# Will this change to a Trainium2 kernel pass its check?

The kernel runs 3 model parts in a row (sana, mpt1b, qwenmoe) on the 8 cores of one Trainium2 chip. It is written with Tile and Bass and kept as a source tree under src/, which a build step joins into one file. The check builds it, runs it in the instruction-level simulator with the race detector on, and compares the outputs with a reference. The source before the change passes.

## The change

~~~diff
--- a/src/mpt1b/order.py
+++ b/src/mpt1b/order.py
@@ -27,13 +27,13 @@
         C[t] = columns.centred(e, m, 3 + t, m.x2[:, t, :], y)
     send = lambda t: x2.__setitem__(t, columns.send(e, c, m, 3 + t, m.x2T[t], C[t]))
     residual(0)
+    send(0)
     mixed(2)
-    send(0)
     residual(1)
     k.gw_up = prepare.fold(e, m, "up", [Gm])
-    send(1)
-    return x2, residual, send
-def mlp_tiles(k, x2, residual, send):
+    residual(2, lambda: send(1))
+    return x2, send
+def mlp_tiles(k, x2, send):
     e, c, m, q, gw = k.e, k.c, k.m, k.q, k.gw_up
     for i in range(4, 8):
         prepare.load_down(e, m, k.ins, i, [])
@@ -41,12 +41,12 @@
     def hidden(t, *calls):
         e.nc.scalar.preload_act_table_set(k.ROOTS)
         k.H.append(up.hidden(e, c, m, t, x2[t], gw, columns.merged(e, c, m, 3 + t, x2[t]), calls))
-    hidden(0, lambda: residual(2))
+    hidden(0, lambda: send(2))
     for i in range(4):
         qprep.load_keys(e, q, k.ins, i, [])
     qprep.load_query(e, q, k.ins, [])
     qprep.load_weights(e, q, k.ins, [])
-    hidden(1, lambda: send(2))
+    hidden(1)
     keys = lambda *parts: [k.keys.append(qprep.turn_keys(e, c, q, i)) for i in parts]
     part = down.parts(e, m, 0, up.turned(e, c, m, 0, k.H[0]), [[], [], [lambda: keys(0, 1)], [lambda: keys(2, 3)]])
     hidden(2, lambda: keys(4, 5, 6, 7))
--- a/src/mpt1b/plan.py
+++ b/src/mpt1b/plan.py
@@ -6,7 +6,7 @@
     def __init__(self, e, small, mine):
         a, self.mine = e.arena, mine
         self.w_qkv = a.place("mw_qkv", "M", 0, [P, KT, 3 * COLS], BF, 0, 3)
-        self.w_o = a.place("mw_o", "M", 24576, [P, KT, COLS], BF, 0, 4)
+        self.w_o = a.place("mw_o", "M", 24576, [P, KT, COLS], BF, 0, 3)
         self.w_up = a.place("mw_up", "D", 20736, [P, KT, HIDDEN], BF, 1, 5)
         self.w_down = a.place("mw_down", "E", 0, [P, HT, D], BF, 3, 6)
         self.xT = [a.place(f"mxT{t}", "XT", 4608 * (5 + t), [P, KT, P], BF, 3, 3) for t in range(TILES)]
--- a/src/qwenmoe/plan.py
+++ b/src/qwenmoe/plan.py
@@ -7,7 +7,7 @@
         self.keys = a.place("qkeys", "W", 0, [P, PAIRS, 2, P], BF, 4, 6)
         self.w_q = a.place("qw_q", "W", 16384, [P, KT, COLS], BF, 4, 6)
         self.w_kv = a.place("qw_kv", "M", 0, [P, KT, 2, COLS], BF, 4, 6)
-        self.vals = a.place("qvals", "M", 16384, [P, PAIRS, 2, P], BF, 6, 6)
+        self.vals = a.place("qvals", "M", 16384, [P, PAIRS, 2, P], BF, 4, 6)
         self.w_o = a.place("qw_o", "D", 0, [P, KT, COLS], BF, 4, 6)
         s = Shelf(a, "W", 28160)
         self.b3 = s.put("qb3", [B, 3 * COLS], BF, 4, 6)
~~~

## Review

The diff reorders send and residual in src/mpt1b/order.py and shortens the life of mw_o while vals begins earlier. This look reads the whole of src/mpt1b/order.py around both hunks: what do residual, mixed and send run, and in which order?

~~~text
$ cat -n src/mpt1b/order.py | sed -n '1,70p'
1	from src.mpt1b import columns, down, mix, oproj, prepare, qkv, scores, up
2	from src.qwenmoe import prepare as qprep
3	def attention(k, x):
4	    e, c, m = k.e, k.c, k.m
5	    Gm = prepare.make_G(e, m, k.more, "mpt1b_g_m", [m.G_read])
6	    for i in range(8, 16, 2):
7	        prepare.load_up(e, m, k.ins, i, i + 2, [x[2]])
8	    load = lambda i, mark: prepare.load_down(e, m, k.ins, i, [*k.free_sana, mark])
9	    QK, T, S, X, here, M, C, x2 = {}, {}, {}, {}, {}, {}, {}, {}
10	    def scored(t):
11	        T[t] = qkv.turned(e, c, m, t, QK[t])
12	        S[t] = [scores.scores(e, m, t, h, [T[t], k.alibi]) for h in range(2)]
13	    def mixed(t):
14	        X[t] = [scores.turned(e, c, m, t, h, S[t][h]) for h in range(2)]
15	        here[t] = mix.mixed(e, c, m, t, X[t])
16	    M[0] = columns.merged(e, c, m, 0, x[0])
17	    for t in range(3):
18	        QK[t] = qkv.queries_keys(e, c, m, t, x[t], k.gw_qkv, M[t], [lambda: scored(t - 1)] if t else [])
19	        if t < 2:
20	            M[t + 1] = columns.merged(e, c, m, t + 1, x[t + 1])
21	        qkv.values(e, m, t, M[t], [lambda: mixed(t - 1)] if t else [])
22	        if t:
23	            load(2 * t - 2, here[t - 1]), load(2 * t - 1, here[t - 1])
24	    scored(2)
25	    def residual(t, *calls):
26	        y = oproj.residual(e, m, t, k.p.y0[:, t + 1, 0:256], here[t], calls)
27	        C[t] = columns.centred(e, m, 3 + t, m.x2[:, t, :], y)
28	    send = lambda t: x2.__setitem__(t, columns.send(e, c, m, 3 + t, m.x2T[t], C[t]))
29	    residual(0)
30	    mixed(2)
31	    send(0)
32	    residual(1)
33	    k.gw_up = prepare.fold(e, m, "up", [Gm])
34	    send(1)
35	    return x2, residual, send
36	def mlp_tiles(k, x2, residual, send):
37	    e, c, m, q, gw = k.e, k.c, k.m, k.q, k.gw_up
38	    for i in range(4, 8):
39	        prepare.load_down(e, m, k.ins, i, [])
40	    k.H, k.keys = [], []
41	    def hidden(t, *calls):
42	        e.nc.scalar.preload_act_table_set(k.ROOTS)
43	        k.H.append(up.hidden(e, c, m, t, x2[t], gw, columns.merged(e, c, m, 3 + t, x2[t]), calls))
44	    hidden(0, lambda: residual(2))
45	    for i in range(4):
46	        qprep.load_keys(e, q, k.ins, i, [])
47	    qprep.load_query(e, q, k.ins, [])
48	    qprep.load_weights(e, q, k.ins, [])
49	    hidden(1, lambda: send(2))
50	    keys = lambda *parts: [k.keys.append(qprep.turn_keys(e, c, q, i)) for i in parts]
51	    part = down.parts(e, m, 0, up.turned(e, c, m, 0, k.H[0]), [[], [], [lambda: keys(0, 1)], [lambda: keys(2, 3)]])
52	    hidden(2, lambda: keys(4, 5, 6, 7))
53	    k.read = [e.pe.at()]
54	    return down.summed(e, c, m, 0, part)
55	def home(k, t, y):
56	    k.y1[t // 2].send(k.m.y1_all[t][:], k.m.y1[:, t, :], [y])
57	def last(k, t, here):
58	    home(k, t, down.summed(k.e, k.c, k.m, t, here))
~~~

The lines show that residual(2) runs oproj.residual from inside hidden(0) in the old code, and that residual(2, lambda: send(1)) passes a call into oproj.residual in the new. From line 26, this look reads src/mpt1b/oproj.py: where does oproj.residual run the calls, and what does it read and write?

~~~text
$ cat -n src/mpt1b/oproj.py | sed -n '1,40p'
1	from src.common.consts import ALU
2	from src.common.project import project
3	from src.common.ticks import wait
4	from src.mpt1b.config import ROWS
5	def residual(e, m, t, y0, arrived, meanwhile=()):
6	    nc, v = e.nc, e.nc.vector
7	    e.stream.wait(nc.tensor, "m_o")
8	    wait(nc.tensor, arrived)
9	    bank = e.acc.take(nc.tensor)
10	    out = bank.f32[:, 0:256]
11	    last = project(nc.tensor, out, lambda k: m.mixT[t][:, k, :], lambda k: m.w_o[:, k, :], ROWS, (), meanwhile)
12	    wait(v, (e.pe, e.pe.mark(last)))
13	    k = e.dve.mark(v.tensor_tensor(out=m.x2[:, t, :], in0=out, in1=y0, op=ALU.add))
14	    bank.free = ((e.dve, k),)
15	    return e.dve, k
~~~

The lines of src/mpt1b/order.py leave open who unpacks the tuple that attention returns and who places lives by phase number. From the names in the diff, this look greps callers and arena phases: where are attention, mlp_tiles and the arena steps set?

~~~text
$ grep -rnE 'mlp_tiles|\.attention\(|arena\.(step|phase|open|close|enter|begin|end|next)|def place|Arena\(' src
src/mpt1b/order.py:36:def mlp_tiles(k, x2, residual, send):
src/schedule.py:42:        self.x2 = mpt1b.attention(self, sana.tail(self, sana.attention(self)))
src/schedule.py:44:        y = mpt1b.mlp_tiles(self, *self.x2)
src/common/arena.py:20:    def place(self, name, region, offset, shape, dtype, first, last):
src/common/env.py:10:        self.arena = Arena(self.nc, es)
src/build.py:181:    def place(name):
~~~

Line 11 of src/mpt1b/oproj.py hands the calls to project while one bank of e.acc is held, and the grep put attention and mlp_tiles at src/schedule.py lines 42 and 44, where self.x2 is unpacked. This look reads that file: which steps lie between phases, and when are the tiles of phases 3 and 4 placed or released?

~~~text
$ cat -n src/schedule.py | sed -n '36,96p'
36	        mprep.small_loads(e, self.m, ins, here)
37	        prepare.small_loads(e, p, ins, here)
38	        mprep.load_attention(e, self.m, ins, "qk", [])
39	        prepare.clear(e, p)
40	        mprep.start(e, self.m)
41	    def first(self):
42	        self.x2 = mpt1b.attention(self, sana.tail(self, sana.attention(self)))
43	    def second(self):
44	        y = mpt1b.mlp_tiles(self, *self.x2)
45	        self.tokens = tokens.handed_over(self.e, self.c, self.q, self.m.y1, y)
46	        mpt1b.home(self, 0, y)
47	        self.y0.finish()
48	    def third(self):
49	        e, c, m, q = self.e, self.c, self.m, self.q
50	        qprep.load_values(e, q, self.ins, [self.tokens])
51	        qprep.load_out(e, q, self.ins, [])
52	        e.nc.scalar.preload_act_table_set(self.ROOTS)
53	        s, h = qwenmoe.Steps(self, self.tokens), up.turned(e, c, m, 1, self.H[1])
54	        here = down.parts(e, m, 1, h, [[], [s.project], [], [s.query, s.score]])
55	        h = up.turned(e, c, m, 2, self.H[2])
56	        self.part = down.parts(e, m, 2, h, [[s.soften], [s.weigh], [s.mix, lambda: mpt1b.last(self, 1, here)], []])
57	        self.y2.send(q.y2_all[:], q.y2[:], [oproj.output(e, c, q, s.here)])
58	        self.y1[0].finish()
59	    def fourth(self):
60	        mpt1b.last(self, 2, self.part)
61	        self.y2.finish()
62	        self.y1[1].finish()
63	        self.e.exchange.finish()
64	def store_y0(tc, k, out):
65	    y0, q = out[:, :].rearrange("(t p) d -> p t d", p=128), tc.nc.sync
66	    with tc.If(q.partition_id() == 0):
67	        for r in range(8):
68	            part = k.y0.buf[r - 1, :, :].rearrange("p (t n) -> p t n", t=4) if r else k.p.y0[:]
69	            q.dma_start(out=y0[:, :, 256 * r:256 * r + 256], in_=part[:, :, 0:256])
70	            q.dma_start(out=y0[:, :, 2048 + 24 * r:2072 + 24 * r], in_=part[:, :, 256:280])
71	def section(tc, k, name, body):
72	    nc, done, end, loads = tc.nc, {}, tc.alloc_semaphore(f"end_{name}"), tc.alloc_semaphore(f"loads_{name}")
73	    with tc.tile_critical(name=name, done=done):
74	        block = nc.cur_bb.bb
75	        first = len(block.instructions)
76	        body()
77	        touched = {True: set(), False: set()}
78	        for i in block.instructions[first:]:
79	            touched[i.engine == nc.sync.engine] |= {a.bass_ap.tensor.name for a in (*i.ins, *i.outs) if getattr(a, "bass_ap", None) is not None}
80	        for engine in (nc.tensor, nc.scalar, nc.vector):
81	            engine.drain().then_inc(end, 1)
82	        nc.gpsimd.nop().then_inc(end, 1)
83	        nc.sync.drain().then_inc(loads, 1)
84	        done[end, 4] = k.e.memory(touched[False])
85	        done[loads, 1] = k.e.memory(touched[True] - touched[False])
86	def run(tc, ins, outs):
87	    q = tc.nc.sync
88	    with ExitStack() as es:
89	        k = Stack(tc, es, ins)
90	        with tc.tile_critical(name="first", no_gpsimd_drain=True):
91	            k.start()
92	            k.first()
93	        section(tc, k, "second", k.second)
94	        y1 = lambda q, t: q.dma_start(out=outs[1][128 * t:128 * t + 128, :].rearrange("p (r n) -> p r n", r=8), in_=k.m.y1_all[t][:])
95	        section(tc, k, "third", k.third)
96	        tc.no_sync_barrier()
~~~

Lines 41 to 55 show attention in first, mlp_tiles in second and load_values in third; the lines do not show when tiles of phases 3 and 4 are released. The hit at src/common/arena.py line 20 leads here: what decides the waits between a tile of M and its successor, first and last phases, and does overlap raise an error?

~~~text
$ cat -n src/common/arena.py | sed -n '1,60p'
1	from concourse import mybir
2	REGIONS = {}
3	_top = 0
4	for _name, _bytes in (
5	    ("XT", 8 * 4608),
6	    ("D", 57984),
7	    ("W", 30240),
8	    ("M", 32768),
9	    ("E", 32768),
10	    ("S", 22112),
11	):
12	    REGIONS[_name] = (_top, _bytes)
13	    _top += _bytes
14	class Arena:
15	    def __init__(self, nc, es):
16	        self.nc, self.placed, self.made = nc, [], []
17	        self.base = -(-nc.sbuf_base // 32) * 32
18	        assert self.base + _top <= nc.sbuf_usable_end, (self.base, _top)
19	        es.enter_context(nc.sbuf_tensor("arena", [128, self.base + _top - nc.sbuf_base], mybir.dt.uint8))
20	    def place(self, name, region, offset, shape, dtype, first, last):
21	        size = mybir.dt.size(dtype)
22	        for n in shape[1:]:
23	            size *= n
24	        start, room = REGIONS[region]
25	        assert offset % 32 == 0 and offset + size <= room, (name, offset, size, room)
26	        lo, hi = start + offset, start + offset + size
27	        for other, a, b, f, l in self.placed:
28	            assert hi <= a or b <= lo or last < f or l < first, f"{name} and {other} share bytes"
29	        self.placed.append((name, lo, hi, first, last))
30	        self.made.append(self.nc.alloc_sbuf_tensor_at(name, list(shape), dtype, offset=self.base + lo))
31	        return self.made[-1]
32	class Shelf:
33	    def __init__(self, arena, region, offset=0):
34	        self.arena, self.region, self.offset = arena, region, offset
35	    def put(self, name, shape, dtype, first, last):
36	        t = self.arena.place(name, self.region, self.offset, shape, dtype, first, last)
37	        size = mybir.dt.size(dtype)
38	        for n in shape[1:]:
39	            size *= n
40	        self.offset += -(-size // 32) * 32
41	        return t
~~~

Lines 20 to 31 of src/common/arena.py show that place asserts on byte overlap with overlapping first and last, and no wait is made there. qvals from phase 4 could now collide with a tile of M that lives past phase 3. Which tiles lie in M or share a Shelf there, with which offsets, phases and sizes?

~~~text
$ grep -rnE '"M"|^(KT|PAIRS|COLS|P|ROWS|B|HIDDEN|TILES|HT|CHUNK)\b.*=|m\.w_o|q\.vals|m_o\b|q_v|mixT' src
src/mpt1b/mix.py:16:    return e.exchange.send(f"mmix{t}", [(m.mixT[t][:], m.mine[slot][:], "repeat", "R p j t -> S p (R j) t")], slot, [(e.act, k)])
src/mpt1b/config.py:2:COLS, HIDDEN, HT = 256, 1024, 8
src/mpt1b/config.py:5:ROWS = [128] * KT
src/mpt1b/plan.py:8:        self.w_qkv = a.place("mw_qkv", "M", 0, [P, KT, 3 * COLS], BF, 0, 3)
src/mpt1b/plan.py:9:        self.w_o = a.place("mw_o", "M", 24576, [P, KT, COLS], BF, 0, 4)
src/mpt1b/plan.py:14:        self.mixT = [a.place(f"mmixT{t}", "XT", 4608 * (1 + t), [P, KT, P], BF, 3, 3 + t // 2) for t in range(TILES)]
src/mpt1b/prepare.py:16:    e.stream.put("m_o", [rows_of(m.w_o[:], I["mpt1b_w_o"])], after)
src/mpt1b/oproj.py:7:    e.stream.wait(nc.tensor, "m_o")
src/mpt1b/oproj.py:11:    last = project(nc.tensor, out, lambda k: m.mixT[t][:, k, :], lambda k: m.w_o[:, k, :], ROWS, (), meanwhile)
src/qwenmoe/tokens.py:33:    e.stream.wait(pe, "q_q", "q_k", "q_v")
src/qwenmoe/mix.py:5:    e.stream.wait(pe, "q_vals")
src/qwenmoe/mix.py:14:                last = pe.matmul(mo[:, h, b:b + 1], q.vals[:, 2 * b + h, j, :], q.pT[:, j, h, b:b + 1], start=False,
src/qwenmoe/mix.py:19:    return e.exchange.send("qmix", [(q.mixT[:], q.mix[:], "repeat", "R p j b -> S p (R j) b")], e.exchange.slot(), [(e.dve, k)])
src/qwenmoe/config.py:2:PAIRS = 2 * B
src/qwenmoe/config.py:3:COLS = 256
src/qwenmoe/plan.py:9:        self.w_kv = a.place("qw_kv", "M", 0, [P, KT, 2, COLS], BF, 4, 6)
src/qwenmoe/plan.py:10:        self.vals = a.place("qvals", "M", 16384, [P, PAIRS, 2, P], BF, 6, 6)
src/qwenmoe/plan.py:19:        self.mixT = s.put("qmixT", [P, KT, B], BF, 4, 6)
src/qwenmoe/prepare.py:20:    e.stream.put("q_vals", [cache(q.vals[:], I["qwenmoe_v_past"][:, :, :, :])], after)
src/qwenmoe/oproj.py:11:        pe.matmul(out, q.mixT[:, k, :], q.w_o[:, k, :], start=k == 0, stop=False, skip_group_check=True)
src/sana/config.py:4:COLS = MAIN + REST
src/sana/config.py:5:ROWS = [128] * 16 + [96] * 2
src/common/arena.py:8:    ("M", 32768),
src/common/consts.py:5:P = 128
~~~

The result shows in M mw_qkv from 0, mw_o from 24576 (16 x 256 x 2 bytes if KT is 16, a value not printed), qw_kv and qvals; of the place calls with another region name only that of mmixT, in XT, is printed. Hazards: qvals against mw_o, x2T bytes written before the mmix2 exchange, exchange slots, accumulator banks. From the plan hunk: where do x2T and its neighbours in XT lie, and until when?

~~~text
$ cat -n src/mpt1b/plan.py | sed -n '1,60p'
1	from src.common.arena import Shelf
2	from src.common.consts import BF, F32, P
3	from src.mpt1b.config import COLS, D, HIDDEN, HT, KT, T, TILES
4	LAST = (3, 3, 3, 4, 4, 5)
5	class Plan:
6	    def __init__(self, e, small, mine):
7	        a, self.mine = e.arena, mine
8	        self.w_qkv = a.place("mw_qkv", "M", 0, [P, KT, 3 * COLS], BF, 0, 3)
9	        self.w_o = a.place("mw_o", "M", 24576, [P, KT, COLS], BF, 0, 4)
10	        self.w_up = a.place("mw_up", "D", 20736, [P, KT, HIDDEN], BF, 1, 5)
11	        self.w_down = a.place("mw_down", "E", 0, [P, HT, D], BF, 3, 6)
12	        self.xT = [a.place(f"mxT{t}", "XT", 4608 * (5 + t), [P, KT, P], BF, 3, 3) for t in range(TILES)]
13	        self.x2T = [a.place(f"mx2T{t}", "XT", 4608 * (5 + t), [P, KT, P], BF, 4, 4 + t // 2) for t in range(TILES)]
14	        self.mixT = [a.place(f"mmixT{t}", "XT", 4608 * (1 + t), [P, KT, P], BF, 3, 3 + t // 2) for t in range(TILES)]
15	        self.got = [a.place(f"mgot{t}", "XT", 4608 * (1 + t), [P, 8, COLS], BF, 4 + t // 2, 5 + t) for t in range(TILES)]
16	        self.y1_all = [a.place(f"y1_all{t}", "XT", 4608 * i, [P, 8, COLS], BF, 5 + t, 6 + t // 2) for t, i in enumerate((5, 1, 7))]
17	        self.part = [a.place(f"mpart{i}", "XT", 4608 * 4 * i, [P, D], BF, 4, 6) for i in range(2)]
18	        s, end = Shelf(a, "D", 8192), Shelf(a, "D", 53504)
19	        self.qkN = [s.put(f"mqkN{i}", [P, 2 * COLS], BF, 3, 3) for i in range(2)]
20	        self.vN = s.put("mvN", [P, TILES, COLS], BF, 3, 3)
21	        self.qkT = s.put("mqkT", [P, 4, T], BF, 3, 3)
22	        self.s = [s.put(f"ms{h}", [P, T], F32, 3, 3) for h in range(2)]
23	        self.p = [s.put(f"mp{h}", [P, T], BF, 3, 3) for h in range(2)]
24	        self.bias = end.put("mbias", [P, 2, T], F32, 1, 3)
25	        self.pT = [x.put(f"mpT{h}", [P, T], BF, 3, 3) for h, x in enumerate((s, end))]
26	        self.gap, self.hide = (a.place(f"m{n}", "D", 8192 + at, [P, w], F32, 1, 1) for n, at, w in (("gap", 0, T), ("hide", 1536, P)))
27	        s = Shelf(a, "D", 8192)
28	        self.hid = [s.put(f"mhid{i}", [P, HIDDEN], BF, 4, 6) for i in range(2)]
29	        self.hidT = [s.put(f"mhidT{i}", [P, HT, P], BF, 4, 6) for i in range(2)]
30	        s = small
31	        self.x2 = s.put("mx2", [P, TILES, COLS], F32, 3, 7)
32	        self.y1 = s.put("my1", [P, TILES, COLS], BF, 5, 7)
33	        self.xc = [s.put(f"mxc{i}", [P, COLS], BF, 2, 3 + i) for i in range(2)]
34	        self.own = s.put("mown", [P, 2, COLS], BF, 0, 4)
35	        self.slope_bf = s.put("mslope_bf", [P, 2], BF, 0, 2)
36	        self.slope = s.put("mslope", [P, 4], F32, 0, 2)
37	        self.stat = [s.put(f"mstat{i}", [P, 8], F32, 2, 3 + i // 5) for i in range(2 * TILES)]
38	        self.stats = [s.put(f"mstats{i}", [P, 8, 8], F32, 2, LAST[i]) for i in range(2 * TILES)]
39	        self.tmp = [s.put(f"mtmp{i}", [P, 8], F32, 2, LAST[i]) for i in range(2 * TILES)]
40	        self.red = [s.put(f"mred{h}", [P, 8], F32, 3, 3) for h in range(2)]
41	        self.md = [s.put(f"mmd{i}", [P, P], BF, 0, 4 + i // 2) for i in range(TILES)]
42	        self.rows = [s.put(f"mrows{i}", [P, P], BF, 2, LAST[i]) for i in range(2 * TILES)]
43	        self.G = s.put("mG", [P, 17, 32], BF, 0, 3)
44	        s = Shelf(a, "W", 24576)
45	        self.gw_qkv = s.put("mgw_qkv", [P, 3 * COLS], BF, 3, 3)
46	        self.gw_up = s.put("mgw_up", [P, HIDDEN], BF, 3, 5)
~~~

Lines 12 and 13 place mx2T{t} on the bytes of mxT{t}, so the send must follow each peer's last read; line 33 gives just two mxc buffers, a further hazard once residual(2) runs earlier. From line 28 of src/mpt1b/order.py: what do columns.centred and columns.send read, write, take and wait for, and how does send reuse mxc and exchange slots?

~~~text
$ cat -n src/mpt1b/columns.py | sed -n '1,70p'
1	from src.common.norm import centre, merge, turn_rows
2	from src.common.ticks import wait
3	from src.common.turn import turn
4	from src.mpt1b.config import EPS_COL, TILES
5	def centred(e, m, i, x, ready):
6	    wait(e.nc.vector, ready, m.xc_free[i % 2])
7	    return centre(e, x, m.stat[i], m.xc[i % 2][:], m.own[:, i // TILES, :])
8	def send(e, c, m, i, dst, mark):
9	    nc, xc = e.nc, m.xc[i % 2]
10	    bank, turned = turn(e, c, [(xc[:, 0:128], 128), (xc[:, 128:256], 128)], [(e.dve, mark)])
11	    m.xc_free[i % 2] = turned
12	    slot = e.exchange.slot(nc.scalar)
13	    wait(nc.scalar, turned)
14	    k = e.act.mark(nc.scalar.copy(m.mine[slot][:], bank.bf16[:, 0:256].rearrange("p (j t) -> p j t", j=2)))
15	    bank.free = ((e.act, k),)
16	    return e.exchange.send(f"m{i}", [(m.stats[i][:], m.stat[i][:], "repeat", "R p s -> S p R s"),
17	                                     (dst[:], m.mine[slot][:], "repeat", "R p j t -> S p (R j) t")], slot, [(e.act, k), (e.dve, mark)])
18	def merged(e, c, m, i, arrived):
19	    wait(e.nc.vector, arrived, m.md_free[i % TILES])
20	    return merge(e, m.stats[i][:], c.eps[:, EPS_COL:EPS_COL + 1], m.tmp[i], m.md[i % TILES][:], m.tmp[i][:, 3:4], False)
21	def rows(e, c, m, i, marks):
22	    mark = turn_rows(e, c, m.md[i % TILES][:], m.rows[i][:], marks[:1])
23	    m.md_free[i % TILES] = mark
24	    return mark
~~~

Lines 6 and 11 show that the mxc wait is the mark left by the send before it, so send(0) with i=3 precedes centred with i=5; that holds in the new order. Lines 10 and 12 take a bank through turn and an exchange slot. Where are slot, send, take, project and turn defined, and how many banks do the pools hold?

~~~text
$ grep -rnE 'class (Exchange|Banks?|Pool|Ring|Stream)|def (slot|take|project|turn|send|finish)\b|\.acc\b|\.acc =|\.exchange =|mine = |\.slot\(|Banks?\(|Ring\(' src
src/mpt1b/down.py:9:    slot = e.exchange.slot()
src/mpt1b/down.py:13:        bank = e.acc.take(pe)
src/mpt1b/down.py:29:    bank = e.acc.take(pe)
src/mpt1b/mix.py:4:    bank = e.acc.take(pe)
src/mpt1b/mix.py:12:    slot = e.exchange.slot(nc.scalar)
src/mpt1b/plan.py:7:        a, self.mine = e.arena, mine
src/mpt1b/columns.py:8:def send(e, c, m, i, dst, mark):
src/mpt1b/columns.py:12:    slot = e.exchange.slot(nc.scalar)
src/mpt1b/up.py:14:        bank = e.acc.take(pe)
src/mpt1b/qkv.py:10:    bank = e.acc.take(pe)
src/mpt1b/qkv.py:22:    bank = e.acc.take(pe)
src/mpt1b/oproj.py:9:    bank = e.acc.take(nc.tensor)
src/qwenmoe/tokens.py:12:    slot = e.exchange.slot()
src/qwenmoe/tokens.py:36:    qk, val = e.acc.take(pe), e.acc.take(pe)
src/qwenmoe/mix.py:19:    return e.exchange.send("qmix", [(q.mixT[:], q.mix[:], "repeat", "R p j b -> S p (R j) b")], e.exchange.slot(), [(e.dve, k)])
src/qwenmoe/order.py:5:    def project(self):
src/qwenmoe/plan.py:17:        self.mine = s.put("qmine", [P, 2, B], BF, 4, 6)
src/qwenmoe/oproj.py:8:    bank = e.acc.take(pe)
src/sana/down.py:9:    bank = e.acc.take(nc.tensor)
src/sana/mix.py:10:    slot = e.exchange.slot(s)
src/sana/plan.py:40:        self.mine = [small.put(f"mine{i}", [P, 2, P], BF, 1, 3 if i else 4) for i in range(4)]
src/sana/columns.py:6:    slot = e.exchange.slot(engine)
src/sana/up.py:25:    bank = e.acc.take(nc.tensor)
src/sana/qkv.py:10:    bank = e.acc.take(nc.tensor)
src/sana/oproj.py:12:    bank = e.acc.take(nc.tensor)
src/common/turn.py:2:def turn(e, c, pieces, ready):
src/common/outputs.py:14:    def send(self, src, ready):
src/common/outputs.py:27:    def finish(self):
src/common/outputs.py:35:    def send(self, dst, src, ready):
src/common/outputs.py:42:    def finish(self):
src/common/gains.py:16:    def turn(self, e, c):
src/common/banks.py:3:class Bank:
src/common/banks.py:13:class Ring:
src/common/banks.py:16:    def take(self, pe):
src/common/stream.py:13:class Stream:
src/common/project.py:1:def project(pe, out, lhs, rhs, rows, more=(), meanwhile=(), soon=()):
src/common/env.py:11:        banks = self.banks = [Bank(self.nc, es, i) for i in range(8)]
src/common/env.py:12:        self.acc = Ring(banks[0:4])
src/common/env.py:13:        self.turns = Ring(banks[4:6])
src/common/env.py:14:        self.side = Ring(banks[6:8])
(48 lines in all)
~~~

The printed part of the list puts acc on four banks and turns on two (src/common/env.py, lines 12 and 13), but stops before the exchange's class. Moving send(2) ahead of hidden(1) may lift the wait for x2[1] that ordered reuse of an exchange slot or semaphore. From src/mpt1b/columns.py line 12: which file in src/common defines the exchange, its slots and counts, and where does project run meanwhile?

~~~text
$ grep -rnE '[Ee]xchange|slot|sem\b|sems|semaphore|meanwhile|SLOTS|wait_ge|then_inc|def send' src/common
src/common/outputs.py:14:    def send(self, src, ready):
src/common/outputs.py:21:                g.remote_dma(self.buf[r - 1, :, :], src, self.arrive.sem, self.sent.sem, peer.peer_pid, peer.peer_routing_id, few(peer.peer_dma_mask))
src/common/outputs.py:22:                g.sem_inc(self.arrive.sem, 7 * ENGINES)
src/common/outputs.py:24:                g.sem_inc(self.sent.sem, ENGINES)
src/common/outputs.py:35:    def send(self, dst, src, ready):
src/common/outputs.py:38:        op = g.remote_dma_broadcast_einops(dst, src, remote_sem=self.arrive.sem, local_sem=self.sent.sem, repeat="R p n -> S p R n")
src/common/stream.py:6:        self.ring = [[tc.alloc_semaphore(f"{name}{i}"), 0] for i in range(depth)]
src/common/stream.py:8:        slot = self.ring[self.turn % len(self.ring)]
src/common/stream.py:10:        if slot[1]:
src/common/stream.py:11:            self.engine.wait_ge(*slot)
src/common/stream.py:12:        return slot
src/common/stream.py:20:        slot = q.next()
src/common/stream.py:23:            q.engine.dma_start(out=out, in_=in_, max_dma_last_dim=piece).then_inc(slot[0], 16)
src/common/stream.py:24:            slot[1] += 16
src/common/stream.py:25:        self.landed[name] = tuple(slot)
src/common/stream.py:28:            engine.wait_ge(*self.landed[name])
src/common/project.py:1:def project(pe, out, lhs, rhs, rows, more=(), meanwhile=(), soon=()):
src/common/project.py:4:        for call in {n - 12: soon, n - 6: meanwhile}.get(k, ()):
src/common/env.py:3:from src.common.exchange import Exchange
src/common/env.py:18:        self.exchange = Exchange(tc)
src/common/exchange.py:2:class Exchange:
src/common/exchange.py:3:    def __init__(self, tc, slots=4):
src/common/exchange.py:5:        self.sent = [Tick(tc, f"sent{i}") for i in range(slots)]
src/common/exchange.py:7:    def slot(self, *engines):
src/common/exchange.py:13:    def send(self, name, parts, slot, ready):
src/common/exchange.py:17:            op = self.g.remote_dma_broadcast_einops(dst, src, remote_sem=arrive.sem, local_sem=self.sent[slot].sem, **{how: pattern})
src/common/exchange.py:19:            self.sent[slot].n += self.g.remote_dma_broadcast_local_sem_inc
src/common/ticks.py:3:        self.sem, self.n = tc.alloc_semaphore(name, fresh=fresh), 0
src/common/ticks.py:5:        inst.then_inc(self.sem, by)
src/common/ticks.py:13:            engine.wait_ge(tick.sem, n)
~~~

The grep points to src/common/exchange.py with four slots, and line 4 of src/common/project.py runs meanwhile at k equal to n - 6, inside the accumulation. From the class at line 2: is the arrival semaphore one per exchange or one per slot, what does slot wait for, and does reordering mmix2 and the sends change any count?

~~~text
$ cat -n src/common/exchange.py | sed -n '1,32p'
1	from src.common.ticks import Tick, wait
2	class Exchange:
3	    def __init__(self, tc, slots=4):
4	        self.tc, self.g = tc, tc.nc.gpsimd
5	        self.sent = [Tick(tc, f"sent{i}") for i in range(slots)]
6	        self.turn = 0
7	    def slot(self, *engines):
8	        i = self.turn % len(self.sent)
9	        self.turn += 1
10	        for eng in engines:
11	            wait(eng, self.sent[i].at())
12	        return i
13	    def send(self, name, parts, slot, ready):
14	        arrive = Tick(self.tc, f"arrive_{name}", fresh=True)
15	        wait(self.g, *ready)
16	        for dst, src, how, pattern in parts:
17	            op = self.g.remote_dma_broadcast_einops(dst, src, remote_sem=arrive.sem, local_sem=self.sent[slot].sem, **{how: pattern})
18	            arrive.n += op.ins.remote_sem_inc()
19	            self.sent[slot].n += self.g.remote_dma_broadcast_local_sem_inc
20	        return arrive.at()
21	    def finish(self):
22	        for tick in self.sent:
23	            wait(self.g, tick.at())
~~~

Line 14 of src/common/exchange.py allocates an arrival semaphore per exchange, and line 11 waits for every earlier local send on that slot, so swapping mmix2 and send(0) keeps four slots in turn and no arrival count is shared. src/mpt1b/up.py line 14 takes banks around the calls. Where does up.hidden run send(2), and what does it hold or wait for then?

~~~text
$ cat -n src/mpt1b/up.py | sed -n '1,45p'
1	from src.common.consts import ACT
2	from src.common.project import project
3	from src.common.ticks import wait
4	from src.common.turn import turn
5	from src.mpt1b.columns import rows
6	from src.mpt1b.config import HT, ROWS, TILES
7	def hidden(e, c, m, t, arrived, gw, marks, meanwhile=()):
8	    nc, pe, s, r = e.nc, e.nc.tensor, e.nc.scalar, []
9	    i = TILES + t
10	    e.stream.wait(pe, *m.up_loads)
11	    wait(pe, arrived)
12	    for half in range(2):
13	        lo = 512 * half
14	        bank = e.acc.take(pe)
15	        def closing():
16	            wait(pe, gw, r[0])
17	            return [(m.rows[i][:], m.gw_up[:, lo:lo + 512])]
18	        last = project(pe, bank.f32, lambda k: m.x2T[t][:, k, :], lambda k: m.w_up[:, k, lo:lo + 512], ROWS, closing,
19	                       meanwhile if half else [lambda: r.append(rows(e, c, m, i, marks))])
20	        wait(s, (e.pe, e.pe.mark(last)), marks[1], m.hid_free[t % 2])
21	        k = e.act.mark(s.activation(out=m.hid[t % 2][:, lo:lo + 512], in_=bank.f32, func=ACT.Gelu_apprx_tanh, scale=m.tmp[i][:, 3:4]))
22	        bank.free = ((e.act, k),)
23	    return e.act, k
24	def turned(e, c, m, t, ready):
25	    hid = m.hid[t % 2]
26	    bank, mark = turn(e, c, [(hid[:, 128 * j:128 * j + 128], 128) for j in range(HT)], [ready])
27	    m.hid_free[t % 2] = mark
28	    v = e.nc.vector
29	    wait(v, mark, m.hidT_free[t % 2])
30	    k = e.dve.mark(v.tensor_copy(m.hidT[t % 2][:].rearrange("p j t -> p (j t)"), bank.bf16))
31	    bank.free = ((e.dve, k),)
32	    return e.dve, k
~~~

Lines 18 to 20 of src/mpt1b/up.py answer the question: send(2) runs in the second half, inside project, while one acc bank is held; the turn it calls likely uses the separate turns pair, since the body of turn was not read. Weighed as open: bodies of turn, centre and Ring.take. What does the check say of the changed kernel?

## Verdict

1. Change: send(0) precedes mixed(2), residual(2) moves into section first with send(1) inside it, and send(2) runs in hidden(0); mw_o ends at phase 3 and qvals begins at 4.
2. Placement: arena.py line 28 asserts on shared bytes only when phases overlap. mw_qkv and mw_o end at 3, and qw_kv was already disjoint from qvals in phase 6. load_values still waits for tokens in third (schedule.py line 50), after the earlier mw_o reads.
3. mx2T0 lies on mxT0. residual(0) waits for mmix0 from the peers, whose mixed(0) follows values(0) on tile 0; send(0) comes after it. send(2) likewise follows residual(2), which waits for mmix2.
4. mxc: residual(2) writes mxc1 with i=5 and waits for the mark left by send(0), i=3 (columns.py lines 6 and 11). send(1) uses mxc0.
5. Semaphores: arrivals are one per exchange (exchange.py line 14); slots turn over four, and the swap of mmix2 and send(0) keeps the number, so later sends keep their slots.
6. Blocking, the heaviest risk: meanwhile runs at n - 6 with an acc bank held. turn likely takes the turns pair; the marks that send(1) and send(2) wait for come from centred calls emitted earlier, so no cycle appears.
7. Open: turn, centre and Ring.take were not read. Most likely outcome: it passes.

Forecast: passes.

## The check

~~~text
tile_stack_sana_mpt1b_qwenmoe.py: 49 modules, 1531 lines
Relative error of output 0 in the simulator: 2.710e-03
Relative error of output 1 in the simulator: 4.012e-03
Relative error of output 2 in the simulator: 4.808e-03
1 passed
~~~

## What the pass rests on

The check passed with errors of 2.7e-03 to 4.8e-03. From line 14 of src/mpt1b/plan.py, mmixT2 lies at 13824 in XT: which tiles of XT held those bytes before phase 3?

~~~text
$ grep -rnE '"XT"' src
src/mpt1b/plan.py:12:        self.xT = [a.place(f"mxT{t}", "XT", 4608 * (5 + t), [P, KT, P], BF, 3, 3) for t in range(TILES)]
src/mpt1b/plan.py:13:        self.x2T = [a.place(f"mx2T{t}", "XT", 4608 * (5 + t), [P, KT, P], BF, 4, 4 + t // 2) for t in range(TILES)]
src/mpt1b/plan.py:14:        self.mixT = [a.place(f"mmixT{t}", "XT", 4608 * (1 + t), [P, KT, P], BF, 3, 3 + t // 2) for t in range(TILES)]
src/mpt1b/plan.py:15:        self.got = [a.place(f"mgot{t}", "XT", 4608 * (1 + t), [P, 8, COLS], BF, 4 + t // 2, 5 + t) for t in range(TILES)]
src/mpt1b/plan.py:16:        self.y1_all = [a.place(f"y1_all{t}", "XT", 4608 * i, [P, 8, COLS], BF, 5 + t, 6 + t // 2) for t, i in enumerate((5, 1, 7))]
src/mpt1b/plan.py:17:        self.part = [a.place(f"mpart{i}", "XT", 4608 * 4 * i, [P, D], BF, 4, 6) for i in range(2)]
src/qwenmoe/plan.py:38:        self.y2_all = a.place("y2_all", "XT", 4608 * 6, [B, 8, COLS], BF, 6, 6)
src/sana/plan.py:11:        self.xt = [a.place(f"xt{i}", "XT", 4608 * i, [P, KT, P], BF, 0, 2) for i in range(8)]
src/common/arena.py:5:    ("XT", 8 * 4608),
~~~

The result shows xt3 of src/sana/plan.py line 11 at the same 13824, alive in phases 0 to 2, so without the wait on here[2] the bytes may still be those of xt3. From the message names: are these bytes checked in lib/concourse before the race detector's own error?

~~~text
$ grep -rnE 'potentially conflicting|RaceCondition|uninitialized|SemaphoreRace' lib/concourse
(library or docs, not printed)
~~~

The grep does not show which fires first. The wait of src/mpt1b/oproj.py line 8 is taken away for tile 2 alone, the projection that the change moved. Does the kernel fail without it, and by which of the two checks?

The wait of src/mpt1b/oproj.py line 8 holds the tensor engine until the mmix2 broadcasts have arrived. The change puts residual(2) into section first, after just residual(1) and the fold behind mixed(2). Without the wait for t = 2, the matmuls read mmixT2 at 13824 of XT, where xt3 lay in phases 0 to 2. The bytes likely are still those of xt3, so the read check should stop the run; had they landed, the race detector should find no order between broadcast and read.

~~~diff
--- a/src/mpt1b/oproj.py
+++ b/src/mpt1b/oproj.py
@@ -5,7 +5,8 @@
 def residual(e, m, t, y0, arrived, meanwhile=()):
     nc, v = e.nc, e.nc.vector
     e.stream.wait(nc.tensor, "m_o")
-    wait(nc.tensor, arrived)
+    if t < 2:
+        wait(nc.tensor, arrived)
     bank = e.acc.take(nc.tensor)
     out = bank.f32[:, 0:256]
     last = project(nc.tensor, out, lambda k: m.mixT[t][:, k, :], lambda k: m.w_o[:, k, :], ROWS, (), meanwhile)
~~~

A bad read is most likely: the tensor engine reads mmixT2 in residual(2), and the message should name xt3 as potentially conflicting with it. Second in likelihood is a data race on mmixT2 between the broadcast and the matmul.

~~~text
tile_stack_sana_mpt1b_qwenmoe.py: 49 modules, 1532 lines
E   concourse.bass_interp.WorkerRaceCondition: Worker process crashed during simulation: 1 (exit code 1), 2 (exit code 1), 3 (exit code 1), 4 (exit code 1), 5 (exit code 1), 6 (exit code 1), 7 (exit code 1), 8 (exit code 1)
E   Worker 1 raised bass_rust.RaceCondition: Multi-core race on timed_kernel/mmixT2_207: prior op issued by core 0, current op issued by core 0 (detected on core 0)
E   READ(timed_kernel/mmixT2_207) without proper synchronization with prior op WRITE(timed_kernel/mmixT2_207) that updates arrive_mmix2 to 2, but this READ only waited on arrive_mmix2 >= 0.
E   Prior Instruction I-2627 :  PL RemoteDMABroadcastHostgenTriggerAnt wait:S[t_act]>=74 out=[dt.bfloat16@timed_kernel/mmixT2_207_set:[[2048, 128], [1, 2048]]] in=[dt.bfloat16@timed_kernel/mine2_192_set:[[256, 128], [1, 256]]] contiguous_bytes=512 remote_sem=147 remote_sem_name=arrive_mmix2 local_sem_update=SyncUpdate(sync_type='semaphore', id=119, ant_name='sent2', update_mode='sem-add-imm', update_value=16, update_reg=None) src_stride_d=0 src_stride_i=262144 src_stride_j=0 dst_stride_s=512 dst_stride_i=262144 dst_stride_j=0 dim_i=128 dim_j=1 dst_shared=False cce=0 cce_dtype=0 replica_group_size=8 port_peer_only=False  layer=timed_kernel
E   Current Instruction I-2702 :  PE Matmult wait:S[t_act]>=69 out=[dt.float32@bank3_set:[[512, 128], [1, 256]]] in=[dt.bfloat16@timed_kernel/mw_o_196_set:[[4096, 128], [1, 256]], dt.bfloat16@timed_kernel/mmixT2_207_set:[[2048, 128], [1, 128]]] start_tensor_calc=True stop_tensor_calc=False tile_size=(128, 128) tile_position=(0, 0)  layer=timed_kernel
E   Prior WRITE AP: PhysicalAccessPattern(ap=[[2048, 128], [1, 256]], offset=0, dtype=dt.bfloat16, dynamic_ap_info=None, memref='timed_kernel/mmixT2_207', memsetref='timed_kernel/mmixT2_207_set', shape_register=None, bass_ap=None)
E   Current READ AP: PhysicalAccessPattern(ap=[[2048, 128], [1, 128]], offset=0, dtype=dt.bfloat16, dynamic_ap_info=None, memref='timed_kernel/mmixT2_207', memsetref='timed_kernel/mmixT2_207_set', shape_register=None, bass_ap=None)
E   Shadow view of prior WRITE:584
E   Shadow view of current READ:765
E   Prior Instruction Traceback:
E     File "test_sim_stack_sana_mpt1b_qwenmoe.py", line 1161, in test_tile_stack_sana_mpt1b_qwenmoe
E       _rtest()
E     File "test_sim_stack_sana_mpt1b_qwenmoe.py", line 867, in test_tile_stack_sana_mpt1b_qwenmoe
E       _ret = tile_stack_sana_mpt1b_qwenmoe_kernel(tc, ins, outs)
E     File "src/main.py:11, in tile_stack_sana_mpt1b_qwenmoe_kernel
E       schedule__run(tc, ins, outs)
E     File "src/schedule.py:92, in schedule__run
E       k.first()
E     File "src/schedule.py:42, in first
E       self.x2 = mpt1b_order__attention(self, sana_order__tail(self, sana_order__attention(self)))
E     File "src/mpt1b/order.py:31, in mpt1b_order__attention
E       mixed(2)
E     File "src/mpt1b/order.py:15, in mixed
E       here[t] = mpt1b_mix__mixed(e, c, m, t, X[t])
E     File "src/mpt1b/mix.py:16, in mpt1b_mix__mixed
E       return e.exchange.send(f"mmix{t}", [(m.mixT[t][:], m.mine[slot][:], "repeat", "R p j t -> S p (R j) t")], slot, [(e.act, k)])
E     File "src/common/exchange.py:17, in send
E       op = self.g.remote_dma_broadcast_einops(dst, src, remote_sem=arrive.sem, local_sem=self.sent[slot].sem, **{how: pattern})
E     File "concourse/bass.py", line 830, in remote_dma_broadcast_einops
E   Current Instruction Traceback:
E     File "test_sim_stack_sana_mpt1b_qwenmoe.py", line 1161, in test_tile_stack_sana_mpt1b_qwenmoe
E       _rtest()
E     File "test_sim_stack_sana_mpt1b_qwenmoe.py", line 867, in test_tile_stack_sana_mpt1b_qwenmoe
E       _ret = tile_stack_sana_mpt1b_qwenmoe_kernel(tc, ins, outs)
E     File "src/main.py:11, in tile_stack_sana_mpt1b_qwenmoe_kernel
E       schedule__run(tc, ins, outs)
E     File "src/schedule.py:92, in schedule__run
E       k.first()
E     File "src/schedule.py:42, in first
...
E     File "src/common/project.py:6, in common_project__project
E       last = pe.matmul(out, lhs(k)[0:r], rhs(k)[0:r], start=k == 0, stop=k == n - 1 and not more)
E   caused by RuntimeError: in instruction I-2702: OpDebugInfo(OpDebugInfoData { op_name: None, tensorizer_id: None, filename: Some("tile_stack_sana_mpt1b_qwenmoe.py"), lineno: Some(581), bass_funcname: Some("common_project__project"), kernel_name: Some("test_tile_stack_sana_mpt1b_qwenmoe:timed_kernel"), 
E   (The other workers' errors are in this exception's `raised`, and on stderr.)
1 failed
~~~

## Why

The changed kernel passed with residual(2) moved into attention, behind mixed(2) in src/mpt1b/order.py. In src/mpt1b/oproj.py the tensor engine waits for here[t] before the matmuls read mixT[t]. With that wait removed for tile 2 alone, the run ended in a RaceCondition on mmixT2: the broadcast updates arrive_mmix2 to 2, but the matmul had waited only for at least 0. This bears out the wait; the runs do not isolate the other reorderings or the new phase numbers.

The try's forecast slipped in putting a bad read of bytes left by xt3 first; the race detector reported the missing order, the outcome ranked second.

In these runs, the tile 2 projection held with its wait on the mmix2 arrival and raced without it.

Read before the verdict: src/mpt1b/order.py:1-70, src/mpt1b/oproj.py:1-40, src/schedule.py:36-96, src/common/arena.py:1-60, src/mpt1b/plan.py:1-60, src/mpt1b/columns.py:1-70, src/common/exchange.py:1-32, src/mpt1b/up.py:1-45.
